# Will this change to a Trainium2 kernel pass its check?

The kernel runs 3 model parts in a row (tinyllama, hgrn, minicpm2) on the 8 cores of one Trainium2 chip. It is written with Tile and Bass and kept as a source tree under src/, which a build step joins into one file. The check builds it, runs it in the instruction-level simulator with the race detector on, and compares the outputs with a reference. The source before the change passes.

## The change

~~~diff
--- a/src/minicpm2/plan.py
+++ b/src/minicpm2/plan.py
@@ -10,8 +10,8 @@
     Buf("m_w_once", (P, KT, (G + 2) * E), BF16, "h_ffn", "h_ffn1"),
     Buf("m_w_qkv", (P, KT, QKV), BF16, "h_ffn1", "m_qkv"),
     Buf("m_w_o", (E, G, D), BF16, "h_ffn", "m_mix"),
-    *weights.bufs("m_w_gate", KT, HID, 1, "m_qkv", "m_ffn"),
-    *weights.bufs("m_w_up", KT, HID, 1, "m_qkv", "m_ffn"),
+    *weights.bufs("m_w_gate", KT, HID, 1, "h_ffn", "m_ffn"),
+    *weights.bufs("m_w_up", KT, HID, 1, "h_ffn", "m_ffn"),
     Buf("m_w_down", (P, HID_TILES, D), BF16, "m_qkv", "m_ffn"),
     Buf("m_rot", (P, P), BF16, "start", "m_qkv"),
     Buf("m_pick", (P, E), BF16, "start", "m_mix"),
--- a/src/schedule.py
+++ b/src/schedule.py
@@ -99,7 +99,7 @@
     h_enter.send_sums(kit, 1)
     mark, send_mix = project(kit, 1)
     send_mix()
-    push(m_qkv.loads(kit) + m_oproj.loads(kit), after=mark)
+    push(m_qkv.loads(kit) + m_oproj.loads(kit) + m_ffn.loads(kit), after=mark)
     for c in range(COUNT):
         h_oproj.run(kit, c)
     behind, ahead = (h_ffn.gate_up(kit, c) for c in range(COUNT))
@@ -124,7 +124,7 @@
     outputs.store_kept(kit, 0, kit.outs[0])
     tok = done.turn(1, kit.kept["h_y"][1])
     mark = m_qkv.run(kit)
-    kit.stream.push(m_cache.value_loads(kit) + m_ffn.loads(kit) + m_ffn.down_loads(kit), after=mark)
+    kit.stream.push(m_cache.value_loads(kit) + m_ffn.down_loads(kit), after=mark)
     done.store(1, tok, kit.outs[1], after=mark)
     m_attention.scores(kit)
     m_attention.mix(kit)
~~~

## Review

The diff moves m_ffn.loads from the push after m_qkv.run to the push after project(kit, 1), and starts m_w_gate and m_w_up at h_ffn in plan.py. Starting from the first file of the diff, what do the buffers around the hunk of src/minicpm2/plan.py look like, and which phases do their neighbours span?

~~~text
$ cat -n src/minicpm2/plan.py | sed -n '1,60p'
1	from src.common import weights
2	from src.common.arena import Buf
3	from src.common.types import BF16, CORES, F32, P
4	from src.minicpm2.config import B, D, E, G, HEADS, HID, HID_TILES, KT, PAIRS, PAST, POS_TILES
5	ROW = PAST + 1
6	QKV = G * 2 * E + 2 * E + E
7	PLAN = [
8	    Buf("m_v_sb", (P, B, POS_TILES * E), BF16, "m_qkv", "m_attend"),
9	    Buf("m_kT", (P, PAIRS, ROW), BF16, "t_mix", "m_attend"),
10	    Buf("m_w_once", (P, KT, (G + 2) * E), BF16, "h_ffn", "h_ffn1"),
11	    Buf("m_w_qkv", (P, KT, QKV), BF16, "h_ffn1", "m_qkv"),
12	    Buf("m_w_o", (E, G, D), BF16, "h_ffn", "m_mix"),
13	    *weights.bufs("m_w_gate", KT, HID, 1, "m_qkv", "m_ffn"),
14	    *weights.bufs("m_w_up", KT, HID, 1, "m_qkv", "m_ffn"),
15	    Buf("m_w_down", (P, HID_TILES, D), BF16, "m_qkv", "m_ffn"),
16	    Buf("m_rot", (P, P), BF16, "start", "m_qkv"),
17	    Buf("m_pick", (P, E), BF16, "start", "m_mix"),
18	    Buf("m_spread", (B, HEADS), BF16, "start", "m_attend"),
19	    Buf("m_qb", (P, (PAIRS + 1) * HEADS), BF16, "h_ffn1", "m_attend"),
20	    Buf("m_x_own", (P, 2, B), BF16, "h_close", "m_qkv"),
21	    Buf("m_sq", (P, KT, B), BF16, "m_qkv", "m_ffn"),
22	    Buf("m_xg", (P, KT, B), BF16, "m_qkv", "m_qkv"),
23	    Buf("m_rstd_col", (B, 1), F32, "m_qkv", "m_qkv"),
24	    Buf("m_rstd_split", (B, 2, 1), BF16, "m_qkv", "m_qkv"),
25	    Buf("m_rstd", (P, B), F32, "m_qkv", "m_qkv"),
26	    Buf("m_raw", (P, G + 1, B), BF16, "m_qkv", "m_qkv"),
27	    Buf("m_v_new", (B, 2, E), BF16, "m_qkv", "m_attend"),
28	    Buf("m_v_rep", (HEADS, P), BF16, "m_qkv", "m_attend"),
29	    Buf("m_p", (HEADS, ROW), BF16, "m_attend", "m_attend"),
30	    Buf("m_top", (HEADS, 1), F32, "m_attend", "m_attend"),
31	    Buf("m_sum", (HEADS, 1), F32, "m_attend", "m_attend"),
32	    Buf("m_pT", (P, POS_TILES + 3, HEADS), BF16, "m_attend", "m_attend"),
33	    Buf("m_diag", (HEADS, 2, HEADS), BF16, "h_ffn1", "m_attend"),
34	    Buf("m_halves", (P, HEADS), BF16, "m_attend", "m_mix"),
35	    Buf("m_mix", (E, B, G), BF16, "m_mix", "m_mix"),
36	    Buf("m_part", (P, KT, B), BF16, "m_mix", "m_ffn"),
37	    Buf("m_x1", (P, KT, B), F32, "m_mix", "m_close"),
38	    Buf("m_gx", (P, KT, B), BF16, "m_ffn", "m_ffn"),
39	    Buf("m_sq2", (P, KT, B), BF16, "m_ffn", "m_ffn"),
40	    Buf("m_rstd2", (B, 1), F32, "m_ffn", "m_ffn"),
41	    Buf("m_rstd2_split", (B, 2, 1), BF16, "m_ffn", "m_ffn"),
42	    Buf("m_rstd_t", (P, B), F32, "m_ffn", "m_ffn"),
43	    Buf("m_both", (P, 2, HID_TILES, B), F32, "m_ffn", "m_ffn"),
44	    Buf("m_act", (P, HID_TILES, B), F32, "m_ffn", "m_ffn"),
45	    Buf("m_hid", (P, HID_TILES, B), BF16, "m_ffn", "m_ffn"),
46	    Buf("m_last", (P, KT, B), BF16, "m_ffn", "m_close"),
47	    Buf("m_y", (P, KT, B), BF16, "m_close", "end"),
48	    Buf("m_y_tok", (B, D), BF16, "m_close", "end"),
49	]
~~~

The printed plan gives each Buf a first and a last phase, with m_w_gate and m_w_up passed through weights.bufs and ending at m_ffn. The class comes from src/common/arena.py, imported on line 2. How does that file place a Buf?

~~~text
$ cat -n src/common/arena.py | sed -n '1,75p'
1	from dataclasses import dataclass
2	from concourse import mybir
3	from src.common.chunks import BLOCK, COUNT, H, fill
4	from src.common.epochs import INDEX
5	ALIGN = 64
6	LIMIT = 212_736
7	SMALL = 1024
8	SEED = 7
9	@dataclass(frozen=True)
10	class Buf:
11	    name: str
12	    shape: tuple
13	    dtype: object
14	    born: str
15	    dies: str
16	    @property
17	    def bytes(self):
18	        n = mybir.dt.size(self.dtype)
19	        for extent in self.shape[1:]:
20	            n *= extent
21	        return -(-n // ALIGN) * ALIGN
22	    def meets(self, other):
23	        return INDEX[self.born] <= INDEX[other.dies] and INDEX[other.born] <= INDEX[self.dies]
24	def each(name, shape, dtype, born, dies):
25	    return [Buf(f"{name}{c}", fill(shape, c), dtype, born, dies) for c in range(COUNT)]
26	def split_col(name, born, dies):
27	    out = each(name, (BLOCK, H), mybir.dt.float32, born, dies)
28	    return out + [Buf(f"{name}{c}_split", fill((BLOCK, 2, H), c), mybir.dt.bfloat16, born, dies) for c in range(COUNT)]
29	def fit(order):
30	    at, top, placed = {}, 0, []
31	    for b in order:
32	        spot = 0
33	        for lo, hi in sorted((at[p.name], at[p.name] + p.bytes) for p in placed if p.meets(b)):
34	            if spot + b.bytes <= lo:
35	                break
36	            spot = max(spot, hi)
37	        at[b.name] = spot
38	        top = max(top, spot + b.bytes)
39	        placed.append(b)
40	    return at, top
41	def pack(bufs, rounds=600):
42	    order = sorted(bufs, key=lambda b: (b.bytes < SMALL, INDEX[b.born] - INDEX[b.dies], -b.bytes))
43	    large = sum(b.bytes >= SMALL for b in bufs)
44	    at, top = fit(order)
45	    seed = SEED
46	    for _ in range(rounds):
47	        if top <= LIMIT:
48	            break
49	        seed = (seed * 1103515245 + 12345) % 2**31
50	        i, j = seed // 7 % large, seed // 7919 % large
51	        trial = list(order)
52	        trial.insert(j, trial.pop(i))
53	        found = fit(trial)
54	        if found[1] <= top:
55	            order, (at, top) = trial, found
56	    assert top <= LIMIT, f"the plan needs {top} bytes a partition"
57	    return at
58	class Arena:
59	    def __init__(self, pool, bufs):
60	        self.pool, self.bufs, self.at = pool, {b.name: b for b in bufs}, pack(bufs)
61	        assert len(self.bufs) == len(bufs), "two buffers of one name"
62	    def take(self, name):
63	        b = self.bufs.pop(name)
64	        return self.pool.tile(list(b.shape), b.dtype, name=name, offset=self.at[name])
65	    def again(self, name):
66	        b = self.bufs[name]
67	        return self.pool.tile(list(b.shape), b.dtype, name=name, offset=self.at[name])
68	    def take_chunks(self, name, count):
69	        return [self.take(f"{name}{i}") for i in range(count)]
~~~

The diff hunks of src/schedule.py show pushes at about lines 102 and 127 with an after=mark argument. In what order do the pushes and runs around both hunks stand?

~~~text
$ cat -n src/schedule.py | sed -n '66,145p'
66	    t_attention.mix(kit, 0)
67	    t_oproj.send(kit, 0)
68	    t_attention.mix(kit, 2)
69	    t_oproj.send(kit, 1)
70	    kit.vectors.finish()
71	    h_project.biases(kit)
72	    m_setup.matrices(kit)
73	    evac = Evac(kit.nc)
74	    m_cache.turn_keys(kit, evac, range(0, 6))
75	    for c in range(COUNT):
76	        t_oproj.run(kit, c)
77	    m_cache.turn_keys(kit, evac, range(6, 12))
78	    wave = t_ffn.gate_up(kit, 0).wave_steps(4)
79	    mark = wave[0]()
80	    push(loads[4:] + t_ffn.down_loads(kit) + h_project.loads(kit) + h_oproj.loads(kit) + h_ffn.loads(kit), after=mark)
81	    steps.run(wave[1:])
82	    t_ffn.down(kit, 0)
83	def second_layer(kit):
84	    push = kit.stream.push
85	    wave = t_ffn.gate_up(kit, 1).wave_steps(4)
86	    steps.run(wave[:1])
87	    h_enter.fold_gain(kit)
88	    steps.run(wave[1:3])
89	    t_ffn.close(kit, 0)
90	    h_enter.send(kit, 0)
91	    steps.run(wave[3:])
92	    push(h_ffn.down_loads(kit))
93	    h_enter.send_sums(kit, 0)
94	    t_ffn.down(kit, 1)
95	    send_mix = project(kit, 0)[1]
96	    t_ffn.close(kit, 1)
97	    h_enter.send(kit, 1)
98	    send_mix()
99	    h_enter.send_sums(kit, 1)
100	    mark, send_mix = project(kit, 1)
101	    send_mix()
102	    push(m_qkv.loads(kit) + m_oproj.loads(kit), after=mark)
103	    for c in range(COUNT):
104	        h_oproj.run(kit, c)
105	    behind, ahead = (h_ffn.gate_up(kit, c) for c in range(COUNT))
106	    steps.run(behind.steps()[:2])
107	    m_setup.blanks(kit)
108	    steps.run(ahead.steps())
109	    steps.run(behind.steps()[2:])
110	    with kit.tc.issue_after(behind.made.ins):
111	        m_qkv.double(kit)
112	    rest = h_ffn.down(kit, 0).steps()
113	    steps.run(h_ffn.down(kit, 1).steps())
114	    m_qkv.enter(kit)
115	    return rest
116	def project(kit, c):
117	    groups = h_project.steps(kit, c)
118	    first = groups[0]()
119	    kept = outputs.keep(kit, c, kit.kept["h_in"][c][0])
120	    steps.run(groups[1:])
121	    return first, lambda: h_oproj.send(kit, c, after=kept)
122	def third_layer(kit, rest):
123	    done = Outputs(kit)
124	    outputs.store_kept(kit, 0, kit.outs[0])
125	    tok = done.turn(1, kit.kept["h_y"][1])
126	    mark = m_qkv.run(kit)
127	    kit.stream.push(m_cache.value_loads(kit) + m_ffn.loads(kit) + m_ffn.down_loads(kit), after=mark)
128	    done.store(1, tok, kit.outs[1], after=mark)
129	    m_attention.scores(kit)
130	    m_attention.mix(kit)
131	    m_oproj.run(kit, meanwhile=lambda: steps.run(rest))
132	    m_ffn.run(kit, meanwhile=lambda: last_stores(kit, done))
133	    m_close.run(kit)
134	def last_stores(kit, done):
135	    done.store(0, done.turn(0, kit.kept["h_y"][0]), kit.outs[1])
136	    outputs.store_kept(kit, 1, kit.outs[0])
~~~

pack in src/common/arena.py places by phase overlap, meets is inclusive, and an overfull plan fails the assert on line 56 of src/common/arena.py; schedule lines 102 and 127 hold the pushes. Hazards: space, reuse before readers finish, queue blocking, a missing count. Kit.stream at line 102 leads to src/common/stream.py: how does push order its loads against mark and existing entries?

~~~text
$ cat -n src/common/stream.py | sed -n '1,60p'
1	from dataclasses import dataclass
2	from concourse import mybir
3	RING = 24
4	SYNC = mybir.DependencyInfo(mybir.DependencyClass.Sync, mybir.DependencyReason.DATA)
5	@dataclass(frozen=True)
6	class Load:
7	    tile: object
8	    moves: tuple
9	class Stream:
10	    def __init__(self, tc):
11	        self.tc, self.nc, self.turn = tc, tc.nc, 0
12	        self.ring = [tc.alloc_semaphore(f"stream{i}") for i in range(RING)]
13	    def push(self, loads, after=None):
14	        for load in loads:
15	            sem = self.ring[self.turn % RING]
16	            self.turn += 1
17	            with self.tc.tile_critical(name=f"load{self.turn}", done={(sem, 16 * len(load.moves)): [load.tile[:]]}) as section:
18	                for out, src in load.moves:
19	                    self.nc.sync.dma_start(out=out, in_=src).then_inc(sem, 16)
20	            if after is not None:
21	                self.tc.add_manual_dep(section, after.ins.name, SYNC, reason="leave the DMA engines to the exchange")
22	def strips(out, src, count):
23	    n = src.shape[-1] // count
24	    cut = [slice(i * n, (i + 1) * n) for i in range(count)]
25	    return tuple((out[:, :, c], src[:, :, c]) if len(src.shape) == 3 else (out[:, c], src[:, c]) for c in cut)
26	def whole(tile, src, count=1):
27	    return Load(tile, strips(tile[:], src, count))
~~~

Those lines did not show what m_ffn.loads on schedule line 127 returns, nor the sizes that weights.bufs gives m_w_gate and m_w_up. Following the name m_ffn and the imports under src/minicpm2, which loads does src/minicpm2/ffn.py build, when does it take the tiles, and which instructions read them?

~~~text
$ cat -n src/minicpm2/ffn.py | sed -n '1,70p'
1	from src.common import norms
2	from src.common.matmul import accumulate
3	from src.common.stream import Load, strips
4	from src.common.types import ACT, P
5	from src.common.weights import Weights, rows
6	from src.minicpm2.config import B, D, HID, HID_TILES, KT
7	STARTS = [*range(0, (HID_TILES - 1) * P, P), HID - P]
8	SKIP = (HID_TILES - 1) * P - STARTS[-1]
9	def loads(kit):
10	    kit.kept["m_w_gu"] = pair = [Weights(kit, f"m_w_{name}", KT, 1) for name in ("gate", "up")]
11	    return [load for w, name in zip(pair, ("gate", "up")) for load in w.loads((0, rows(kit.ins[f"minicpm2_w_{name}"])))]
12	def down_loads(kit):
13	    w_down = kit.kept["m_w_down"] = kit.take("m_w_down")
14	    kit.nc.gpsimd.memset(w_down[0:SKIP, HID_TILES - 1, :], 0.0)
15	    src, full = kit.ins["minicpm2_w_down"], (HID_TILES - 1) * P
16	    return [
17	        Load(w_down, strips(w_down[:, 0 : HID_TILES - 1, :], rows(src[0:full, :]), 3) + strips(w_down[SKIP:P, HID_TILES - 1, :], src[full:HID, :], 3)),
18	    ]
19	def run(kit, meanwhile):
20	    nc = kit.nc
21	    gate, up = kit.kept.pop("m_w_gu")
22	    x1 = kit.kept["m_x1"]
23	    gx, sq, col, rstd = kit.take("m_gx"), kit.take("m_sq2"), kit.take("m_rstd2"), kit.take("m_rstd_t")
24	    nc.vector.tensor_mul(gx[:], x1[:], kit.vectors.cols_of("m_g_m", KT).unsqueeze(2).to_broadcast([P, KT, B]))
25	    nc.scalar.activation(sq[:], x1[:], ACT.Square)
26	    sums = kit.bank("acc", [B, 1])
27	    accumulate(nc, sums[:], [(sq[:, k, :], kit.consts.ones_col[:]) for k in range(KT)])
28	    norms.finish(kit, col[:], sums[:], 1.0 / D)
29	    halves = kit.take("m_rstd2_split")
30	    norms.split(kit, col[:], halves)
31	    both, act, hid = kit.take("m_both"), kit.take("m_act"), kit.take("m_hid")
32	    pair = [kit.bank("acc", [P, HID_TILES, B]) for _ in range(2)]
33	    for ps, w in zip(pair, (gate, up)):
34	        for i, lo in enumerate(STARTS):
35	            accumulate(nc, ps[:, i, :], [(w.at(k, lo, P), gx[:, k, :]) for k in range(KT)])
36	        if w is gate:
37	            norms.spread(kit, halves, rstd[:])
38	    for half, ps in enumerate(pair):
39	        nc.vector.tensor_mul(both[:, half], ps[:], rstd[:].unsqueeze(1).to_broadcast([P, HID_TILES, B]))
40	    nc.scalar.activation(act[:], both[:, 0], ACT.Silu)
41	    nc.vector.tensor_mul(hid[:], act[:], both[:, 1])
42	    down(kit, kit.kept.pop("m_w_down"), hid)
43	    meanwhile()
44	def down(kit, w_down, hid):
45	    nc = kit.nc
46	    last, got = kit.take("m_last"), kit.boxes.next(0, B, KT)
47	    ps = kit.bank("acc", [P, KT, B])
48	    for m in range(KT):
49	        accumulate(nc, ps[:, m, :], [(w_down[:, i, m * P : (m + 1) * P], hid[:, i, :]) for i in range(HID_TILES)])
50	    nc.scalar.copy(last[:], ps[:])
51	    kit.line.gather(got, last[:])
52	    kit.kept["m_last_all"] = got
~~~

The plan on printed lines uses phases such as h_ffn, h_ffn1 and m_qkv, and weights.bufs for the two moved tensors, but no line yet shows the phase list. Which Buf declarations and epoch names, across src/, have lifetimes that touch h_ffn through m_qkv and so compete for the space of m_w_gate and m_w_up?

~~~text
$ grep -rnE 'INDEX|EPOCHS|"h_ffn1?"|"h_ffn1?",|def bufs|weights\.bufs|^(D|KT|HID|HID_TILES|E|G|P|B|QKV) *=|"h_close"' src
src/minicpm2/config.py:2:B = 24
src/minicpm2/config.py:4:D = 1536
src/minicpm2/config.py:5:KT = 12
src/minicpm2/config.py:6:G = 3
src/minicpm2/config.py:7:E = 64
src/minicpm2/config.py:11:HID = 480
src/minicpm2/config.py:12:HID_TILES = 4
src/minicpm2/plan.py:6:QKV = G * 2 * E + 2 * E + E
src/minicpm2/plan.py:10:    Buf("m_w_once", (P, KT, (G + 2) * E), BF16, "h_ffn", "h_ffn1"),
src/minicpm2/plan.py:11:    Buf("m_w_qkv", (P, KT, QKV), BF16, "h_ffn1", "m_qkv"),
src/minicpm2/plan.py:12:    Buf("m_w_o", (E, G, D), BF16, "h_ffn", "m_mix"),
src/minicpm2/plan.py:13:    *weights.bufs("m_w_gate", KT, HID, 1, "m_qkv", "m_ffn"),
src/minicpm2/plan.py:14:    *weights.bufs("m_w_up", KT, HID, 1, "m_qkv", "m_ffn"),
src/minicpm2/plan.py:19:    Buf("m_qb", (P, (PAIRS + 1) * HEADS), BF16, "h_ffn1", "m_attend"),
src/minicpm2/plan.py:20:    Buf("m_x_own", (P, 2, B), BF16, "h_close", "m_qkv"),
src/minicpm2/plan.py:33:    Buf("m_diag", (HEADS, 2, HEADS), BF16, "h_ffn1", "m_attend"),
src/common/outputs.py:5:    *each("y_tok", (BLOCK, H, 2 * P), BF16, "h_ffn1", "m_close"),
src/common/outputs.py:7:    Buf("y_all", (BLOCK, max(BLOCKS), CORES * 2 * P), BF16, "h_close", "m_close"),
src/common/arena.py:4:from src.common.epochs import INDEX
src/common/arena.py:23:        return INDEX[self.born] <= INDEX[other.dies] and INDEX[other.born] <= INDEX[self.dies]
src/common/arena.py:42:    order = sorted(bufs, key=lambda b: (b.bytes < SMALL, INDEX[b.born] - INDEX[b.dies], -b.bytes))
src/common/epochs.py:13:    "h_ffn",
src/common/epochs.py:14:    "h_ffn1",
src/common/epochs.py:15:    "h_close",
src/common/epochs.py:23:INDEX = {name: i for i, name in enumerate(ORDER)}
src/common/weights.py:8:def bufs(name, k, n, parts, born, dies, p=P):
src/common/boxes.py:4:HID_TILES = 4
src/common/types.py:5:P = 128
src/tinyllama/config.py:2:D = 2048
src/tinyllama/config.py:3:KT = 16
src/tinyllama/config.py:5:E = 64
src/tinyllama/config.py:6:HID = 704
src/tinyllama/config.py:8:HID_TILES = (0, 128, 256, 384, 512, HID - 128)
src/tinyllama/plan.py:30:    *weights.bufs("t_w_o", KT, OWN, 1, "start", "t_mix"),
src/tinyllama/plan.py:38:    *[b for name in ("gate", "up") for b in weights.bufs(f"t_w_{name}", KT, HID, GU_PARTS, "start", [f"t_wave{i}" for i in range(GU_PARTS)])],
src/tinyllama/plan.py:39:    *weights.bufs("t_w_down", len(HID_TILES), D, len(HID_TILES), "start", "h_project"),
src/hgrn/config.py:2:D = 1536
src/hgrn/config.py:3:KT = 12
src/hgrn/config.py:9:HID = 512
src/hgrn/config.py:10:HID_TILES = (0, 128, 256, 384)
(52 lines in all)
~~~

Stream.push takes 24 semaphores in turn and issues on the sync engine; ffn.loads takes both tiles before line 103 of schedule. The grep put ORDER in src/common/epochs.py but truncated at 40 of 52 lines, hiding hgrn rows. Following the m_w_gate epoch h_ffn, which HGRN buffers die at h_ffn or earlier?

~~~text
$ cat -n src/hgrn/plan.py | sed -n '1,60p'
1	from src.common import weights
2	from src.common.arena import Buf, each, split_col
3	from src.common.chunks import T, WIDEST
4	from src.common.types import BF16, CORES, F32, P
5	from src.hgrn.config import CH, CT, D, HID, HID_TILES, KT, OWN, PAD
6	SCRATCH = ("pre", "keep", "lose")
7	PLAN = [
8	    *weights.bufs("h_w_yuf", KT, 3 * CH + PAD, 1, "t_attend", "h_mix"),
9	    Buf("h_w_o", (CT, 2 * CORES, OWN), BF16, "t_attend", "h_ffn"),
10	    *weights.bufs("h_w_gate", KT, HID, 1, "t_attend", "h_ffn1"),
11	    *weights.bufs("h_w_up", KT, HID, 1, "t_attend", "h_ffn1"),
12	    *weights.bufs("h_w_down", CORES * len(HID_TILES), OWN, 1, "t_wave3", "m_mix"),
13	    Buf("h_half_bias", (CT, 2), F32, "start", "h_mix"),
14	    *each("h_sq0", (P, 2, T), BF16, "t_wave0", "h_mix"),
15	    *each("h_ss0", (1, 2, T), BF16, "t_wave0", "h_mix"),
16	    *split_col("h_rstd0_col", "h_project", "h_mix"),
17	    *each("h_rstd0", (P, T), F32, "h_project", "h_mix"),
18	    *[Buf(f"h_{name}{m}", (CT, 3 if name == "pre" else 1, WIDEST), F32, "h_project", "h_mix") for m in range(2) for name in SCRATCH],
19	    *[b for m in range(2) for b in each(f"h_trail{m}_", (CT, 1, T), F32, "h_project", "h_mix")],
20	    *each("h_mixT", (CT, 2, T), BF16, "h_project", "h_mix"),
21	    *each("h_x1", (P, 2, T), F32, "h_mix", "m_mix"),
22	    *each("h_sq", (P, 2, T), BF16, "h_mix", "h_ffn"),
23	    *each("h_gx", (P, 2, T), BF16, "h_mix", "h_ffn1"),
24	    *each("h_ss", (1, 2, T), BF16, "h_mix", "h_ffn1"),
25	    *split_col("h_rstd_col", "h_ffn", "h_ffn1"),
26	    *each("h_rstd", (P, T), F32, "h_ffn", "h_ffn1"),
27	    *each("h_hid", (P, len(HID_TILES), T), BF16, "h_ffn", "h_close"),
28	    *each("h_y", (P, 2, T), BF16, "h_ffn", "m_close"),
29	]
~~~

Buf.meets compares indices from src/common/epochs.py, where the previous grep showed h_ffn on line 13, and schedule line 102 takes the tiles before h_oproj.run on line 104. What is the complete order of epochs on each side of h_ffn?

~~~text
$ grep -rnE . src/common/epochs.py
1:ORDER = (
2:    "start",
3:    "t_qkv",
4:    "t_attend",
5:    "t_mix",
6:    "t_ffn",
7:    "t_wave0",
8:    "t_wave1",
9:    "t_wave2",
10:    "t_wave3",
11:    "h_project",
12:    "h_mix",
13:    "h_ffn",
14:    "h_ffn1",
15:    "h_close",
16:    "m_qkv",
17:    "m_attend",
18:    "m_mix",
19:    "m_ffn",
20:    "m_close",
21:    "end",
22:)
23:INDEX = {name: i for i, name in enumerate(ORDER)}
~~~

ORDER in src/common/epochs.py sets h_ffn just after h_mix; h_w_yuf and h_mixT die at h_mix, while h_w_gate, h_w_up and h_w_down stay live alongside the moved weights. Arena's 212736-byte assert needs every neighbour and dimension. From Buf, each and the extents printed so far, which other declarations outlive h_project, and what are T, WIDEST, PAST, OWN and CT?

~~~text
$ grep -rnE '(Buf|each|split_col|bufs)\(f?"([^hm]|.[^_]).*"(h_project|h_mix|h_ffn1?|h_close|m_[a-z]+|end)"|Buf\([a-z]|^(T|H|BLOCKS?|COUNT|WIDEST|PAST|PAIRS|POS_TILES|HEADS|OWN|CT|CH|PAD|CORES|S|HD|GU_PARTS|[A-Z, ]*HEADS)\b.*=' src
src/minicpm2/config.py:3:PAIRS = 12
src/minicpm2/config.py:8:PAST = 640
src/minicpm2/config.py:9:POS_TILES = 5
src/minicpm2/config.py:10:HEADS = B * G
src/common/outputs.py:5:    *each("y_tok", (BLOCK, H, 2 * P), BF16, "h_ffn1", "m_close"),
src/common/outputs.py:6:    *each("y_keep", (P, CORES, 2, T), BF16, "h_project", "m_ffn"),
src/common/outputs.py:7:    Buf("y_all", (BLOCK, max(BLOCKS), CORES * 2 * P), BF16, "h_close", "m_close"),
src/common/arena.py:25:    return [Buf(f"{name}{c}", fill(shape, c), dtype, born, dies) for c in range(COUNT)]
src/common/arena.py:28:    return out + [Buf(f"{name}{c}_split", fill((BLOCK, 2, H), c), mybir.dt.bfloat16, born, dies) for c in range(COUNT)]
src/common/consts.py:6:    Buf("ident", (P, P), BF16, "start", "end"),
src/common/consts.py:8:    Buf("turn", (P, P), BF16, "start", "m_attend"),
src/common/consts.py:9:    Buf("ones_col", (P, 1), BF16, "start", "end"),
src/common/consts.py:10:    Buf("minus_half", (P, 1), F32, "start", "end"),
src/common/consts.py:12:    Buf("vecs", (P, P), F32, "start", "end"),
src/common/chunks.py:4:COUNT = len(WIDTHS)
src/common/chunks.py:5:WIDEST = max(WIDTHS)
src/common/chunks.py:6:BLOCK = 128
src/common/chunks.py:7:BLOCKS = tuple(w // BLOCK for w in WIDTHS)
src/common/chunks.py:8:T, H = "t", "h"
src/common/weights.py:10:    return [Buf(f"{name}.{i}", (p, b - a, n), BF16, born, ends[i]) for i, (a, b) in enumerate(part_sizes(k, parts))]
src/common/boxes.py:6:    *[b for i in range(2) for b in each(f"box{i}", (P, CORES, 2, T), BF16, "start", "end")],
src/common/boxes.py:7:    *[b for i in range(2) for b in each(f"row_box{i}", (CORES, 2, T), BF16, "start", "end")],
src/common/boxes.py:8:    Buf("hid_box", (P, CORES * HID_TILES * TOKENS), BF16, "start", "end"),
src/common/workspace.py:6:    *[Buf(f"glu_both{i}", (P, 2, WIDEST), F32, "start", "end") for i in range(RING)],
src/common/workspace.py:7:    *[Buf(f"glu_act{i}", (P, WIDEST), F32, "start", "end") for i in range(RING)],
src/common/types.py:6:CORES = 8
src/common/types.py:8:PAIRS = ("core_a", "core_b")
src/tinyllama/config.py:4:HEADS = 4
src/tinyllama/config.py:7:OWN = 256
src/tinyllama/config.py:12:GU_PARTS = 4
src/tinyllama/plan.py:7:    *[Buf(f"t_x{j}", (P, D), BF16, "start", "start") for j in range(TILES)],
src/tinyllama/plan.py:16:    *[Buf(f"t_w_{name}", (P, KT, E), BF16, "start", "t_qkv") for name in "kv"],
src/tinyllama/plan.py:20:    *[Buf(f"t_{name}", (P, TOKENS), BF16, "start", "t_qkv") for name in ("cos", "sin")],
src/tinyllama/plan.py:21:    *[Buf(f"t_rstd_{name}", (P, TOKENS), F32, "t_qkv", "t_qkv") for name in "kq"],
src/tinyllama/plan.py:22:    *[Buf(f"t_raw{m}", (P, TOKENS), BF16, "t_qkv", "t_qkv") for m in range(3)],
src/tinyllama/plan.py:23:    *[Buf(f"t_tmp{m}", (P, TOKENS), BF16, "t_qkv", "t_qkv") for m in range(3)],
src/tinyllama/plan.py:24:    *[Buf(name, (P, TOKENS), BF16, "t_qkv", "t_attend") for name in ("t_q0", "t_q1", "t_k")],
src/tinyllama/plan.py:26:    *[Buf(f"t_p{j}", (P, HEADS, (j + 1) * P), BF16, "t_attend", "t_attend") for j in range(TILES)],
src/tinyllama/plan.py:27:    *[Buf(f"t_pT{j}", (P, j + 1, HEADS, P), BF16, "t_attend", "t_attend") for j in range(TILES)],
src/tinyllama/plan.py:28:    *[Buf(f"t_{name}{j}", (P, HEADS), F32, "t_attend", "t_attend") for j in range(TILES) for name in ("top", "sum")],
(49 lines in all)
~~~

The 40 of 49 lines showed y_keep, boxes and glu scratch alive at h_ffn with PAST 640 and PAIRS 12, but not WIDTHS, TOKENS, hgrn OWN or CT. Hazards still open: bytes at h_ffn1, sync engine order behind m_w_gate, and the ring slot. What are the widths, and which lines issue on sync?

~~~text
$ grep -rnE 'nc\.sync|(engine|queue)=|^(WIDTHS|TOKENS|RING|OWN|CT|CH|PAD)\b.*=|def [a-z_]*loads|Load\(|\.loads\(|loads\[|whole\(|issue_after|queue_after' src
src/minicpm2/close.py:15:    nc.sync.dma_start(out=kit.outs[2][:, :], in_=tok[:])
src/minicpm2/ffn.py:9:def loads(kit):
src/minicpm2/ffn.py:11:    return [load for w, name in zip(pair, ("gate", "up")) for load in w.loads((0, rows(kit.ins[f"minicpm2_w_{name}"])))]
src/minicpm2/ffn.py:12:def down_loads(kit):
src/minicpm2/ffn.py:17:        Load(w_down, strips(w_down[:, 0 : HID_TILES - 1, :], rows(src[0:full, :]), 3) + strips(w_down[SKIP:P, HID_TILES - 1, :], src[full:HID, :], 3)),
src/minicpm2/cache.py:7:def key_loads(kit):
src/minicpm2/cache.py:11:    return [Load(kit.boxes.hid, tuple((keys[:, i : i + step], src[:, i : i + step]) for i in range(0, B, step)))]
src/minicpm2/cache.py:12:def value_loads(kit):
src/minicpm2/cache.py:14:    return [whole(tile, source(kit, "v"))]
src/minicpm2/qkv.py:9:def loads(kit):
src/minicpm2/qkv.py:13:    return [Load(once, ((once[:, :, 0:n], q), (once[:, :, n : n + E], k), (once[:, :, n + E :], v)))]
src/minicpm2/oproj.py:5:def loads(kit):
src/minicpm2/oproj.py:7:    return [whole(w, kit.ins["minicpm2_w_o"].rearrange("(g e) n -> e g n", e=E), 3)]
src/schedule.py:42:def first_loads(kit):
src/schedule.py:44:    push(t_embed.loads(kit))
src/schedule.py:46:    push(t_embed.small_loads(kit) + t_qkv.loads(kit))
src/schedule.py:48:    push(t_oproj.loads(kit))
src/schedule.py:53:    return kit.vectors.loads()
src/schedule.py:59:    loads = t_ffn.loads(kit)
src/schedule.py:60:    push(vectors(kit) + m_cache.key_loads(kit) + loads[:4])
src/schedule.py:80:    push(loads[4:] + t_ffn.down_loads(kit) + h_project.loads(kit) + h_oproj.loads(kit) + h_ffn.loads(kit), after=mark)
src/schedule.py:102:    push(m_qkv.loads(kit) + m_oproj.loads(kit), after=mark)
src/schedule.py:110:    with kit.tc.issue_after(behind.made.ins):
src/schedule.py:127:    kit.stream.push(m_cache.value_loads(kit) + m_ffn.loads(kit) + m_ffn.down_loads(kit), after=mark)
src/common/kit.py:27:        self.pid = self.nc.sync.partition_id()
src/common/outputs.py:22:        nc.sync.dma_start(out=out[row : row + BLOCK, :], in_=tok[:, i, :])
src/common/outputs.py:40:            done = self.kit.nc.sync.dma_start(out=out[lo : lo + BLOCK, :].rearrange("p (r f) -> p r f", r=owners), in_=got[:, 0:owners, :])
src/common/stream.py:3:RING = 24
src/common/stream.py:19:                    self.nc.sync.dma_start(out=out, in_=src).then_inc(sem, 16)
src/common/stream.py:26:def whole(tile, src, count=1):
src/common/stream.py:27:    return Load(tile, strips(tile[:], src, count))
src/common/consts.py:45:    def loads(self):
src/common/consts.py:46:        return [Load(self.rows, tuple(self.moves))]
src/common/rope.py:4:    return Load(tok, ((tok[:, :, 0, :], src.rearrange("(j p) e -> p j e", p=P)),))
src/common/chunks.py:1:TOKENS = 384
src/common/chunks.py:2:WIDTHS = (256, 128)
src/common/weights.py:19:    def loads(self, *sources, count=1):
src/common/weights.py:23:            out.append(Load(tile, sum(moves, ())))
src/common/workspace.py:4:RING = 2
src/tinyllama/config.py:7:OWN = 256
(65 lines in all)
~~~

TOKENS is 384 with widths 256 and 128; the matched load and store lines issue on sync, and the 40 of 65 lines did not show hgrn's Load entries, OWN or CT. Tiles taken at schedule line 102 precede h_oproj.run on line 104. Following that order, does any function in src/hgrn take or use an h_mix-dying tile from line 104 onwards?

~~~text
$ grep -rnE '^def |\.take|kept\[|kept\.pop|^(OWN|CT|CH|PAD) ?=|\.loads\(' src/hgrn
src/hgrn/config.py:5:OWN = 256
src/hgrn/config.py:6:CH = 192
src/hgrn/config.py:7:CT = 96
src/hgrn/config.py:8:PAD = 128 - CT
src/hgrn/project.py:6:def loads(kit):
src/hgrn/project.py:7:    kit.kept["h_w_yuf"] = w = Weights(kit, "h_w_yuf", KT, 1)
src/hgrn/project.py:9:    return w.loads(*[(i * CH, rows(kit.ins[f"hgrn_w_{name}"])) for i, name in enumerate("yuf")])
src/hgrn/project.py:10:def biases(kit):
src/hgrn/project.py:11:    half = kit.take("h_half_bias")
src/hgrn/project.py:14:    kit.kept["h_half_bias"] = half
src/hgrn/project.py:15:def steps(kit, c):
src/hgrn/project.py:16:    gy_all, ss_all = kit.kept["h_in"][c]
src/hgrn/project.py:17:    rstd, mixT = kit.take(f"h_rstd0{c}"), kit.take(f"h_mixT{c}")
src/hgrn/project.py:26:def group(kit, m, i, gy_all, factors, banks):
src/hgrn/project.py:27:    w = kit.kept["h_w_yuf"]
src/hgrn/project.py:35:def scan(kit, c, m, ps, rstd, mixT):
src/hgrn/project.py:38:    trail = kit.take(f"h_trail{m}_{c}")
src/hgrn/project.py:41:    nc.scalar.activation(keep[:, 0], pre[:, 2, :], ACT.Tanh, bias=kit.kept["h_half_bias"][:, m : m + 1], scale=0.5)
src/hgrn/project.py:49:    kit.kept[f"h_state{m}"] = trail
src/hgrn/vectors.py:2:def add(kit):
src/hgrn/enter.py:5:def fold_gain(kit):
src/hgrn/enter.py:6:    w, gain = kit.kept["h_w_yuf"].tiles[0], kit.vectors.cols_of("h_g_a", KT)
src/hgrn/enter.py:9:def send(kit, c):
src/hgrn/enter.py:10:    y, sq = kit.kept["t_y"][c], kit.take(f"h_sq0{c}")
src/hgrn/enter.py:14:    kit.kept["h_ready"] = (y_all, sq)
src/hgrn/enter.py:15:def send_sums(kit, c):
src/hgrn/enter.py:16:    (y_all, sq), ss = kit.kept.pop("h_ready"), kit.take(f"h_ss0{c}")
src/hgrn/ffn.py:6:def loads(kit):
src/hgrn/ffn.py:7:    kit.kept["h_w_gu"] = pair = [Weights(kit, f"h_w_{name}", KT, 1) for name in ("gate", "up")]
src/hgrn/ffn.py:8:    return zipped(*[w.loads((0, rows(kit.ins[f"hgrn_w_m{name}"]))) for w, name in zip(pair, ("gate", "up"))])
src/hgrn/ffn.py:9:def down_loads(kit):
src/hgrn/ffn.py:10:    tile = kit.take("h_w_down.0")
src/hgrn/ffn.py:11:    kit.kept["h_w_down"] = Weights(kit, "h_w_down", CORES * len(HID_TILES), 1, [tile])
src/hgrn/ffn.py:13:def gate_up(kit, c):
src/hgrn/ffn.py:14:    gx_all, ss_all = kit.kept["h_feed"][c]
src/hgrn/ffn.py:15:    rstd, hid = kit.take(f"h_rstd{c}"), kit.take(f"h_hid{c}")
src/hgrn/ffn.py:18:    return glu.GateUp(kit, feed, kit.kept["h_w_gu"], HID_TILES, factors, hid, box(kit, c))
src/hgrn/ffn.py:19:def box(kit, c):
src/hgrn/ffn.py:21:def down(kit, c):
src/hgrn/ffn.py:22:    y = kit.take(f"h_y{c}")
(48 lines in all)
~~~

The rows that were visible show h_mixT and scan tiles taken in project, and 8 of 48 lines, with any residual code, stayed hidden. Still open: h_mix-dying tiles used by h_oproj.run after schedule line 102. Which lines of src/ read or declare t_y, h_x1, h_feed and h_w_o, and what else is declared to die at h_project or h_mix?

~~~text
$ grep -rnE 't_y\b|"t_y|h_x1|h_feed|"h_w_o|h_mixT|"h_sq|"h_gx|"h_ss"|h_ss\{|"h_(mix|project|ffn)"\)' src
src/tinyllama/plan.py:32:    *each("t_x1", (P, 2, T), F32, "t_mix", "h_project"),
src/tinyllama/plan.py:39:    *weights.bufs("t_w_down", len(HID_TILES), D, len(HID_TILES), "start", "h_project"),
src/tinyllama/plan.py:40:    *each("t_hid", (P, len(HID_TILES), T), BF16, "t_ffn", "h_project"),
src/tinyllama/plan.py:41:    *each("t_y", (P, 2, T), BF16, "t_ffn", "m_close"),
src/tinyllama/ffn.py:29:    y = kit.take(f"t_y{c}")
src/tinyllama/ffn.py:30:    kit.kept.setdefault("t_y", []).append(y)
src/hgrn/project.py:17:    rstd, mixT = kit.take(f"h_rstd0{c}"), kit.take(f"h_mixT{c}")
src/hgrn/project.py:19:    kit.kept.setdefault("h_mixT", []).append(mixT)
src/hgrn/plan.py:8:    *weights.bufs("h_w_yuf", KT, 3 * CH + PAD, 1, "t_attend", "h_mix"),
src/hgrn/plan.py:9:    Buf("h_w_o", (CT, 2 * CORES, OWN), BF16, "t_attend", "h_ffn"),
src/hgrn/plan.py:13:    Buf("h_half_bias", (CT, 2), F32, "start", "h_mix"),
src/hgrn/plan.py:14:    *each("h_sq0", (P, 2, T), BF16, "t_wave0", "h_mix"),
src/hgrn/plan.py:15:    *each("h_ss0", (1, 2, T), BF16, "t_wave0", "h_mix"),
src/hgrn/plan.py:16:    *split_col("h_rstd0_col", "h_project", "h_mix"),
src/hgrn/plan.py:17:    *each("h_rstd0", (P, T), F32, "h_project", "h_mix"),
src/hgrn/plan.py:18:    *[Buf(f"h_{name}{m}", (CT, 3 if name == "pre" else 1, WIDEST), F32, "h_project", "h_mix") for m in range(2) for name in SCRATCH],
src/hgrn/plan.py:19:    *[b for m in range(2) for b in each(f"h_trail{m}_", (CT, 1, T), F32, "h_project", "h_mix")],
src/hgrn/plan.py:20:    *each("h_mixT", (CT, 2, T), BF16, "h_project", "h_mix"),
src/hgrn/plan.py:21:    *each("h_x1", (P, 2, T), F32, "h_mix", "m_mix"),
src/hgrn/plan.py:22:    *each("h_sq", (P, 2, T), BF16, "h_mix", "h_ffn"),
src/hgrn/plan.py:23:    *each("h_gx", (P, 2, T), BF16, "h_mix", "h_ffn1"),
src/hgrn/plan.py:24:    *each("h_ss", (1, 2, T), BF16, "h_mix", "h_ffn1"),
src/hgrn/enter.py:10:    y, sq = kit.kept["t_y"][c], kit.take(f"h_sq0{c}")
src/hgrn/ffn.py:14:    gx_all, ss_all = kit.kept["h_feed"][c]
src/hgrn/ffn.py:24:    return glu.Down(kit, box(kit, c), kit.kept["h_w_down"], HID_TILES, kit.kept["h_x1"][c][:], y[:])
src/hgrn/oproj.py:9:    kit.kept["h_w_o"] = w = kit.take("h_w_o")
src/hgrn/oproj.py:14:    kit.line.gather(got, kit.kept["h_mixT"][c][:], after=after)
src/hgrn/oproj.py:18:    w, mix, y = kit.kept["h_w_o"], kit.kept["h_mix_all"][c], kit.kept["t_y"][c]
src/hgrn/oproj.py:32:    kit.kept.setdefault("h_x1", []).append(x1)
src/hgrn/oproj.py:33:    kit.kept.setdefault("h_feed", []).append((gx_all, ss_all))
~~~

The last lines show h_oproj reading h_w_o, which dies at h_ffn, and t_y, which dies at m_close; both overlap the new birth of m_w_gate, so neither can share its bytes. The open remainders are the exact packing, the sync order and the ring waits, which were not fully read. Does the check pass with these loads pushed earlier?

## Verdict

1. The change takes m_w_gate and m_w_up at src/schedule.py line 102 and starts their plan life at h_ffn instead of m_qkv.
2. Shared bytes: formerly both loads followed m_qkv.run. h_oproj.run, on line 104, reads h_w_o (dies h_ffn) and t_y (dies m_close) at src/hgrn/oproj.py line 18, so these cannot share. h_w_yuf and h_mixT die at h_mix; their project and send code stands on lines 95-101. Waits of the tile library on former occupants were not read; likely sound.
3. Space: each moved tensor needs 12 * 480 * 2 = 11520 bytes. They now add 23040 bytes to h_ffn through h_close; h_w_gate and h_w_up are live through h_ffn1 of these. The printed extents likely leave room below 212736, but the packing search was not run, and some declarations were not read. This risk weighs most.
4. Sync order: src/common/stream.py line 19 issues loads on sync. The first dependency is mark from project(kit, 1), and store_kept comes on line 124, after the push. No cycle was found, but tile_critical was not read; open, likely harmless.
5. Ring: the two loads take earlier turns and value_loads moves later in the 24 semaphores. Not every list length was read; the former users are likely early loads already consumed. Open, likely harmless.
6. Data: ffn.run still pops m_w_gu and reads the same tiles. Passing is likely.

Forecast: passes.

## The check

~~~text
tile_stack_tinyllama_hgrn_minicpm2.py: 47 modules, 1579 lines
Relative error of output 0 in the simulator: 4.787e-03
Relative error of output 1 in the simulator: 6.377e-03
Relative error of output 2 in the simulator: 6.126e-03
1 passed
~~~

## What the pass rests on

The check passes, so packing, sync order and ring held. The choice on which safety likely rests most is the h_ffn birth in src/minicpm2/plan.py. In lib/concourse/tile.py, how does pool.tile with an offset treat an overlapping older tile that is still to be read?

~~~text
$ grep -rnE 'offset|overlap|release|slot' lib/concourse/tile.py
(library or docs, not printed)
~~~

The lines up to 904 in lib/concourse/tile.py showed collective slots and scheduler slot state, not pool placement by offset; the list stopped at 36 of 136. Which lines in lib/concourse define tile with an offset, and a release?

~~~text
$ grep -rnE 'def tile\(|offset: int \| None|offset is not None|overlapping tile|overlaps? (a|an|with|the) .*tile|def (release|_release|free)[a-z_]*\(|same bytes|manual offset|offset=' lib/concourse
(library or docs, not printed)
~~~

The kit's pool that Arena.take passes the offset to is undetermined: which lines of src/common pass it an offset?

~~~text
$ grep -rnE 'Arena\(|pool|\.again\(' src/common
src/common/outputs.py:13:    nc, y, tok = kit.nc, kit.kept.pop(f"y_keep{c}"), kit.arena.again("y_all")
src/common/arena.py:59:    def __init__(self, pool, bufs):
src/common/arena.py:60:        self.pool, self.bufs, self.at = pool, {b.name: b for b in bufs}, pack(bufs)
src/common/arena.py:64:        return self.pool.tile(list(b.shape), b.dtype, name=name, offset=self.at[name])
src/common/arena.py:67:        return self.pool.tile(list(b.shape), b.dtype, name=name, offset=self.at[name])
src/common/banks.py:5:    def __init__(self, pool):
src/common/banks.py:6:        self.pool, self.turn, self.count = pool, dict.fromkeys(RINGS, 0), 0
src/common/banks.py:11:        return self.pool.tile(list(shape), dtype, name=f"{ring}{self.count}", offset=bank * BANK_BYTES)
src/common/workspace.py:15:        return [self.arena.again(f"{name}{i}") for name in self.names]
~~~

Arena.take calls pool.tile with a fixed offset, and lib/concourse/tile_rust.pyi declares that method with its offset at lines 111 to 128 and a release at 174. What do those stub lines say about an older tile on the same bytes?

~~~text
$ cat -n lib/concourse/tile_rust.pyi | sed -n '100,178p'
(library or docs, not printed)
~~~

The stub in lib/concourse/tile_rust.pyi gives only the signature of tile with an offset and no rule for overlapping lives. The documentation on Tile stays unread. Which lines of docs describe tiles placed at an explicit offset?

~~~text
$ grep -rnE 'offset=|explicit offset|[Oo]verlapping (tiles|slots|offset)|waiting for tile slot|older tile|(release|freed|free).*(last (use|read|access))|last (use|read|access).*(release|free)' docs
(library or docs, not printed)
~~~

The docs page on Tile says that tiles placed by offset may overlap, and that the first write to such a tile is held back until every tile written before it on those bytes has been used for the last time; the printed part did not show how a late read of the older tile ends. The try takes the h_ffn birth away and keeps the early loads: does the kernel then fail, and how?

The h_ffn birth in src/minicpm2/plan.py keeps m_w_gate and m_w_up off the bytes of tiles that live from h_ffn to h_close. With m_qkv as birth again, the loads still go out before h_oproj.run, but the arena may place h_ffn tiles such as h_hid, taken later, on the same bytes. The first write of such a tile likely waits for m_ffn.run to read the weights, while m_ffn.run depends on that very write. The scheduler should then likely stop at the build with a wait for a tile slot.

~~~diff
--- a/src/minicpm2/plan.py
+++ b/src/minicpm2/plan.py
@@ -10,8 +10,8 @@
     Buf("m_w_once", (P, KT, (G + 2) * E), BF16, "h_ffn", "h_ffn1"),
     Buf("m_w_qkv", (P, KT, QKV), BF16, "h_ffn1", "m_qkv"),
     Buf("m_w_o", (E, G, D), BF16, "h_ffn", "m_mix"),
-    *weights.bufs("m_w_gate", KT, HID, 1, "h_ffn", "m_ffn"),
-    *weights.bufs("m_w_up", KT, HID, 1, "h_ffn", "m_ffn"),
+    *weights.bufs("m_w_gate", KT, HID, 1, "m_qkv", "m_ffn"),
+    *weights.bufs("m_w_up", KT, HID, 1, "m_qkv", "m_ffn"),
     Buf("m_w_down", (P, HID_TILES, D), BF16, "m_qkv", "m_ffn"),
     Buf("m_rot", (P, P), BF16, "start", "m_qkv"),
     Buf("m_pick", (P, E), BF16, "start", "m_mix"),
~~~

Likely a deadlock at the build: Tile's scheduler should report a wait for a tile slot, because a tile of the HGRN feed-forward taken later likely shares bytes with m_w_gate or m_w_up, which are read afterwards.

~~~text
tile_stack_tinyllama_hgrn_minicpm2.py: 47 modules, 1579 lines
E   concourse.bass_interp.DeadlockException: Deadlock detected!
E   Tile m_w_up.0_2086 (needed by I-3438, InstRemoteWaitInc from src/common/stream.py:17) is waiting for a slot of tag 'offset=148544 bytes=11520 bufs=1 align_bytes=32' of pool 'arena' (bufs=1); live tiles on the bytes of that tag's free slots: m_w_once_2083.
E   Tile h_gx0_2110 (needed by I-2145, InstTensorScalarPtr from src/hgrn/oproj.py:26) is waiting for a slot of tag 'offset=121920 bytes=1024 bufs=1 align_bytes=32' of pool 'arena' (bufs=1); live tiles on the bytes of that tag's free slots: m_w_gate.0_2085.
E   Tile h_sq0_2109 (needed by I-2148, InstActivation from src/hgrn/oproj.py:27) is waiting for a slot of tag 'offset=124992 bytes=1024 bufs=1 align_bytes=32' of pool 'arena' (bufs=1); live tiles on the bytes of that tag's free slots: m_w_gate.0_2085.
E   If tiles on the same bytes must be live at the same time, give one of them other bytes, for example with offset= or a larger ring window.
Core 0 deadlocked waiting for tile slot m_w_up.0_2086 (space=SB, bytes=1474560, tag=Some("offset=148544 bytes=11520 bufs=1 align_bytes=32_arena_95")) in I-3438
Core 0 deadlocked waiting for tile slot h_gx0_2110 (space=SB, bytes=131072, tag=Some("offset=121920 bytes=1024 bufs=1 align_bytes=32_arena_95")) in I-2145
Core 0 deadlocked waiting for tile slot h_sq0_2109 (space=SB, bytes=131072, tag=Some("offset=124992 bytes=1024 bufs=1 align_bytes=32_arena_95")) in I-2148
Core 0 deadlocked waiting for tile slot h_gx0_2110 (space=SB, bytes=131072, tag=Some("offset=121920 bytes=1024 bufs=1 align_bytes=32_arena_95")) in I-2147
(cores stuck: [0]; every core's waits and its program are in check.log)
1 failed
~~~

## Why

The early push at src/schedule.py line 102 takes m_w_gate and m_w_up before h_oproj.run; m_ffn.run on line 132 reads them. With birth at h_ffn in src/minicpm2/plan.py, Buf.meets counts them as meeting h_sq (dies h_ffn), h_gx and m_w_once (both die h_ffn1), so fit gives them separate bytes. Restoring only the m_qkv birth stopped the build: h_gx0 and h_sq0, written in src/hgrn/oproj.py, waited for slots on bytes held by m_w_gate.0, and m_w_up.0 waited for a slot on bytes held by m_w_once. The runs do not isolate the two tensors.

Here the early push held with birth at h_ffn and failed with birth at m_qkv, while the source before the change held with birth at m_qkv and the later push.

Read before the verdict: src/minicpm2/plan.py:1-60, src/common/arena.py:1-75, src/schedule.py:66-145, src/common/stream.py:1-60, src/minicpm2/ffn.py:1-70, src/hgrn/plan.py:1-60.
